# Will this change to a Trainium2 kernel pass its check?

The kernel runs 3 model parts in a row (tinystar, lstm, stablelm) on the 8 cores of one Trainium2 chip. It is written with Tile and Bass and kept as a source tree under src/, which a build step joins into one file. The check builds it, runs it in the instruction-level simulator with the race detector on, and compares the outputs with a reference. The source before the change passes.

## The change

~~~diff
--- a/src/common/exchange.py
+++ b/src/common/exchange.py
@@ -25,14 +25,16 @@
             peer = get_cc_xor_peer_info(arm.logical, 2)
             self.cc.remote_dma(other, mine, remote_sem=sem, pid=peer.peer_pid, routing_id=peer.peer_routing_id, dma_engine_mask=peer.peer_dma_mask)
         self.cc.wait_inc(sem, get_cc_xor_peer_info(0, 2).peer_dma_mask.bit_count(), acquire=[other])
-    def to_first(self, every, mine, slot):
-        sem = self.cc.sems[self.used]
-        self.used += 1
+    def to_first(self, *sends):
+        sems = self.cc.sems[self.used:self.used + len(sends)]
+        self.used += len(sends)
         peers = [get_cc_xor_peer_info(r, r) for r in range(CORES)]
         for arm in self.tc.SwitchCoreId([mybir.EngineType.Pool], n=NODE):
             r = arm.logical % CORES
             peer = get_cc_xor_peer_info(arm.logical, r)
-            self.cc.remote_dma(slot(r), mine, remote_sem=sem, pid=peer.peer_pid, routing_id=peer.peer_routing_id, dma_engine_mask=peer.peer_dma_mask)
-            if r == 0:
-                self.cc.wait_inc(sem, sum(p.peer_dma_mask.bit_count() for p in peers), acquire=[every])
+            for sem, (every, mine, slot) in zip(sems, sends):
+                self.cc.remote_dma(slot(r), mine, remote_sem=sem, pid=peer.peer_pid, routing_id=peer.peer_routing_id,
+                                   dma_engine_mask=peer.peer_dma_mask)
+                if r == 0:
+                    self.cc.wait_inc(sem, sum(p.peer_dma_mask.bit_count() for p in peers), acquire=[every])
 
--- a/src/duet.py
+++ b/src/duet.py
@@ -60,13 +60,13 @@
             (self.product(0), self.drive(2, (2,)), self.first_rows, self.pump(2), self.drive(2, (3,)), self.turned_rows(0), self.turn(4)),
             (self.statistics, self.pump(3), self.drive(3, low + high), self.turn(2)),
             (self.own_columns, self.pump(3), self.qkv(0), self.qkv(1), self.rotate),
-            (self.pump(3), self.queries, self.scores(0), self.product(1), self.scores(1), self.turned_rows(1), self.rows(0, 1)),
-            (self.pump(3), self.scores(2), self.scores(3), self.weigh(0), self.weigh(1), self.rows(2, 3), self.spread(0), self.spread(1)),
-            (self.pump(6), self.qkv(2), self.mixed(0), self.weigh(2), self.weigh(3), self.mixed(1), self.spread(2), self.spread(3), self.product(2)),
+            (self.pump(3), self.queries, self.product(1), self.scores(0), self.scores(1), self.turned_rows(1), self.rows(0)),
+            (self.pump(3), self.rows(1), self.scores(2), self.scores(3), self.weigh(0), self.weigh(1), self.rows(2, 3), self.spread(0), self.spread(1)),
+            (self.pump(4), self.qkv(2), self.mixed(0), self.weigh(2), self.weigh(3), self.mixed(1), self.spread(2), self.spread(3), self.product(2)),
         )
     def sends(self):
         ls, sl, gather = self.ls, self.sl, self.exchange.gather
-        rows = lambda i: lambda: self.outputs.rows(self.exchange, ls, i)
+        rows = lambda i: lambda: self.exchange.to_first(self.outputs.rows(ls, i))
         tokens, store = lambda: self.outputs.tokens(self.exchange, ls), self.outputs
         return ((), (), (lambda: gather(sl.x[:], ls.first[:]),), (), (rows(0),), (), (rows(1), lambda: store.store_rows(0)), (tokens,))
     def run(self, outputs):
@@ -87,18 +87,19 @@
         self.mix()
         for half in range(2):
             self.exchange.gather(sl.mixall[half][:].rearrange("p r u b -> p r (u b)"), sl.mixt[half][:].rearrange("p u b -> p (u b)"))
-        for i in range(2, 4):
-            outputs.rows(self.exchange, ls, i)
+        self.exchange.to_first(*(outputs.rows(ls, i) for i in range(2, 4)))
         outputs.store_tokens()
         for i in range(1, 4):
             outputs.store_rows(i)
         with Section(lanes, "warm") as s:
             warm(s, arena, 0, self.c.ident[:], sl.w[2][:, 0:2, :], 5)
             s.done(s.pe, sl.w[2], self.c.ident)
+        last = []
         for half in range(2):
             output.run(lanes, arena, sl, half)
             rows = slice(half * 64, half * 64 + 64)
-            self.exchange.to_first(sl.y2all[half][rows], sl.y2[half][rows], lambda r: sl.y2all[half][rows, r, :])
+            last.append((sl.y2all[half][rows], sl.y2[half][rows], lambda r, half=half, rows=rows: sl.y2all[half][rows, r, :]))
+        self.exchange.to_first(*last)
         for half in range(2):
             outputs.store_last(sl.y2all[half], half)
     def mix(self):
--- a/src/outputs.py
+++ b/src/outputs.py
@@ -9,9 +9,9 @@
     def buffers(self):
         return [self.y0[:, :, :], *(t[:, :, :] for t in self.y1)]
     def tokens(self, exchange, ls):
-        exchange.to_first(self.y0[:, :, :], ls.y0[:], lambda r: self.y0[:, r, :])
-    def rows(self, exchange, ls, i):
-        exchange.to_first(self.y1[i][:, :, :], ls.y1[i][:].rearrange("b t u -> b (t u)"), lambda r: self.y1[i][:, r, :])
+        exchange.to_first((self.y0[:, :, :], ls.y0[:], lambda r: self.y0[:, r, :]))
+    def rows(self, ls, i):
+        return self.y1[i][:, :, :], ls.y1[i][:].rearrange("b t u -> b (t u)"), lambda r: self.y1[i][:, r, :]
     def store_tokens(self):
         self.nc.sync.dma_start(out=self.outs[0].rearrange("(i c) d -> i c d", c=8), in_=self.y0[:, :, :], max_dma_last_dim=512,
                                cond=self.pid < 1)
--- a/src/stablelm/attend.py
+++ b/src/stablelm/attend.py
@@ -137,6 +137,6 @@
         n = moves.turn(s, self.c, out, [p.mixb[rows, u * P:(u + 1) * P] for u in range(2)], rows)
         s.give(7, s.dve, moves.copy_after(s, s.dve, p.mixt[half][:].rearrange("p u b -> p (u b)"), out, (s.pe, n)))
         s.done(s.pe, p.m1, p.stack, p.mixb, self.c.ident, self.arena.pairs[1], self.arena.pairs[3])
-        s.hand(s.dve, p.mixt[half])
+        s.alone(self.c, s.dve, p.mixt[half])
         s.done(s.dve, p.mix32, p.mixb, p.stat, p.qkv, self.arena.pairs[1], self.arena.pairs[3])
 
--- a/src/stablelm/heads.py
+++ b/src/stablelm/heads.py
@@ -1,6 +1,9 @@
 from src.common import moves, norm
 from src.common.types import P, Alu, Axis
 from src.stablelm.config import BATCH, E, EPS, GROUPS, HEADS, KT, OWN, PER, ROT
+TURNED = (range(0, 5), range(5, 8))
+def twice(h):
+    return (*TURNED[h], *(8 + k for k in TURNED[h]))
 def halves(p):
     x = p.x[:].rearrange("b r n -> b (r n)")
     return [x[:, h * 512:(h + 1) * 512] for h in range(2)]
@@ -11,14 +14,14 @@
     ready = [norm.centre(s, p.xn[:, h * 512:(h + 1) * 512], x, p) for h, x in enumerate(halves(p))]
     s.done(s.dve, p.mv, p.rstd, p.xn, p.x)
     for h, lane in enumerate((s.dve, s.act)):
-        n = norm.turn(s, c, 6 + h, arena.bank16(6 + h), [p.xn[:, k * P:(k + 1) * P] for k in range(4 * h, 4 * h + 4)], ready[h])
+        n = norm.turn(s, c, 6 + h, arena.bank16(6 + h), [p.xn[:, k * P:(k + 1) * P] for k in TURNED[h]], max(ready))
         lane.wait(s.pe, n)
         scaled(s, lane, arena, p, h)
     s.done(s.pe, p.xn, c.ident, arena.pairs[3])
 def scaled(s, lane, arena, p, h):
     ps = arena.bank16(6 + h)
-    for k in (*range(4 * h, 4 * h + 4), *range(8 + 4 * h, 12 + 4 * h)):
-        i = k % 4
+    for k in twice(h):
+        i = k % 8 - TURNED[h][0]
         norm.scale(s, lane, p.ht[:, k, :], ps[:, i * P:(i + 1) * P], p.vec[:, k:k + 1], p.vec[:, KT + k:KT + k + 1])
     s.give(6 + h, lane)
     s.give(("ht", h), lane)
@@ -30,7 +33,7 @@
     ps = arena.bank(bank)[:, 0:OWN]
     for h in range(2):
         s.claim(s.pe, ("ht", h))
-        for k in (*range(4 * h, 4 * h + 4), *range(8 + 4 * h, 12 + 4 * h)):
+        for k in twice(h):
             nc.tensor.matmul(ps, lhsT=p.ht[:, k, :], rhs=p.w[n][:, k, :], start=k == 0, stop=False)
     k = s.pe.mark(nc.tensor.matmul(ps, lhsT=c.ones[:, 0:P], rhs=p.bias[:, cols], start=False, stop=True))
     s.give(p.w[n].name, s.pe, k)
--- a/src/tinystar/layers.py
+++ b/src/tinystar/layers.py
@@ -6,13 +6,13 @@
         project.run(lanes, arena, c, p, l)
         exchange.gather(p.kvall[l][:], p.kv[:])
         if l == 0:
-            start.later(lanes, arena, c, p, gap)
-        attend.run(lanes, arena, c, p, l, stream, (14, 16)[l])
+            start.later(lanes, arena, c, p, stream, 14, gap)
+        attend.run(lanes, arena, c, p, l, stream, (0, 16)[l])
         if l == 0:
             start.second_vectors(lanes, arena, c, p)
             lanes.nc.gpsimd.memset(p.qt[E:E + 1, :, :], 0.0)
         if l == 0:
             ffn.run(lanes, arena, c, p, l, stream, exchange, (1, 1, 0))
         else:
-            ffn.run(lanes, arena, c, p, l, stream, exchange, (2, 0, 0), y, tail, lambda s: keys.turn(s, 14))
+            ffn.run(lanes, arena, c, p, l, stream, exchange, (2, 2, 0), y, tail, lambda s: keys.turn(s, 14))
 
--- a/src/tinystar/start.py
+++ b/src/tinystar/start.py
@@ -52,9 +52,10 @@
         load.first_vectors(s, ins, p, 1, others)
         load.other_vectors(s, ins, p, 1, others)
     return gap
-def later(lanes, arena, c, p, gap):
+def later(lanes, arena, c, p, stream, loads, gap):
     with Section(lanes, "masks") as s:
         masks(s, arena, c, p, gap)
+        stream.pump(s, loads)
         s.done(s.pe, p.mask, c.ident)
 def second_vectors(lanes, arena, c, p):
     with Section(lanes, "vectors") as s:
~~~

## Review

The diff regroups the transposes in heads.py to five and three tiles, joins remote sends under one core switch, moves pump calls, and replaces hand by alone in attend.py. This look reads lines 1-75 of src/stablelm/heads.py: in which order do the two halves write and read ht, and which matmul opens the accumulation group?

~~~text
$ cat -n src/stablelm/heads.py | sed -n '1,75p'
1	from src.common import moves, norm
2	from src.common.types import P, Alu, Axis
3	from src.stablelm.config import BATCH, E, EPS, GROUPS, HEADS, KT, OWN, PER, ROT
4	def halves(p):
5	    x = p.x[:].rearrange("b r n -> b (r n)")
6	    return [x[:, h * 512:(h + 1) * 512] for h in range(2)]
7	def statistics(s, p):
8	    norm.stats(s, halves(p), p, EPS)
9	    s.hand(s.dve, p.x)
10	def turned(s, arena, c, p):
11	    ready = [norm.centre(s, p.xn[:, h * 512:(h + 1) * 512], x, p) for h, x in enumerate(halves(p))]
12	    s.done(s.dve, p.mv, p.rstd, p.xn, p.x)
13	    for h, lane in enumerate((s.dve, s.act)):
14	        n = norm.turn(s, c, 6 + h, arena.bank16(6 + h), [p.xn[:, k * P:(k + 1) * P] for k in range(4 * h, 4 * h + 4)], ready[h])
15	        lane.wait(s.pe, n)
16	        scaled(s, lane, arena, p, h)
17	    s.done(s.pe, p.xn, c.ident, arena.pairs[3])
18	def scaled(s, lane, arena, p, h):
19	    ps = arena.bank16(6 + h)
20	    for k in (*range(4 * h, 4 * h + 4), *range(8 + 4 * h, 12 + 4 * h)):
21	        i = k % 4
22	        norm.scale(s, lane, p.ht[:, k, :], ps[:, i * P:(i + 1) * P], p.vec[:, k:k + 1], p.vec[:, KT + k:KT + k + 1])
23	    s.give(6 + h, lane)
24	    s.give(("ht", h), lane)
25	    s.done(lane, p.ht, p.vec, arena.pairs[3])
26	def project(s, arena, c, p, n):
27	    nc = s.lanes.nc
28	    bank, cols = 6 + n % 2, slice(n * OWN, (n + 1) * OWN)
29	    s.claim(s.pe, bank)
30	    ps = arena.bank(bank)[:, 0:OWN]
31	    for h in range(2):
32	        s.claim(s.pe, ("ht", h))
33	        for k in (*range(4 * h, 4 * h + 4), *range(8 + 4 * h, 12 + 4 * h)):
34	            nc.tensor.matmul(ps, lhsT=p.ht[:, k, :], rhs=p.w[n][:, k, :], start=k == 0, stop=False)
35	    k = s.pe.mark(nc.tensor.matmul(ps, lhsT=c.ones[:, 0:P], rhs=p.bias[:, cols], start=False, stop=True))
36	    s.give(p.w[n].name, s.pe, k)
37	    lane = s.dve if n % 2 else s.act
38	    s.give(bank, lane, moves.copy_after(s, lane, p.qkv[:, cols], ps, (s.pe, k)))
39	    s.give("qkv", lane)
40	    s.hand(s.pe, p.ht)
41	    s.done(s.pe, p.w[n], p.bias, c.ones, arena.pairs[3])
42	    s.done(lane, p.qkv, arena.pairs[3])
43	def rotate(s, p):
44	    nc = s.lanes.nc
45	    x = p.qkv[:, 0:2 * OWN].rearrange("p (h t r) -> p h t r", h=2 * HEADS, r=ROT)[:, :, 0:2, :]
46	    a, b = (p.rot[:, i, :].rearrange("p (h t r) -> p h t r", t=2, r=ROT) for i in range(2))
47	    s.claim(s.dve, "qkv")
48	    s.dve.wait_self()
49	    s.dve.mark(nc.vector.tensor_tensor(a, x, p.cs[:, 0:2, :].unsqueeze(1).to_broadcast([P, 2 * HEADS, 2, ROT]), Alu.mult))
50	    for t in range(2):
51	        one = p.cs[:, 2 + t:3 + t, :].to_broadcast([P, 2 * HEADS, ROT])
52	        s.dve.mark(nc.vector.tensor_tensor(b[:, :, t, :], x[:, :, 1 - t, :], one, Alu.mult))
53	    s.dve.wait_self()
54	    n = s.dve.mark(nc.vector.tensor_tensor(x, a, b, Alu.add))
55	    s.dve.wait_self()
56	    q, k = p.qkv[:, 0:OWN], p.qkv[:, OWN:2 * OWN]
57	    s.dve.mark(nc.vector.tensor_tensor(k, q, k, Alu.mult))
58	    s.dve.wait_self()
59	    s.dve.mark(nc.vector.tensor_reduce(p.stat[:, 7, :], k.rearrange("p (h e) -> p h e", e=E), axis=Axis.X, op=Alu.add))
60	    moves.copy_after(s, s.act, p.qd[:], q, (s.dve, n))
61	    s.done(s.dve, p.qkv, p.rot, p.cs, p.stat)
62	    s.done(s.act, p.qkv, p.qd)
63	def regroup(s, p, ps, values, out, picks, rows=slice(0, P)):
64	    nc, n = s.lanes.nc, rows.stop - rows.start
65	    spread = p.conv[:, picks, 0:n].rearrange("p (c j) -> p c j", j=PER)
66	    cols = n // PER
67	    first = rows.start // PER
68	    wide = values[:, first:first + cols].unsqueeze(2).to_broadcast([P, cols, PER])
69	    k = s.dve.mark(nc.vector.tensor_tensor(spread, wide, p.place[:].unsqueeze(1).to_broadcast([P, cols, PER]), Alu.mult))
70	    s.pe.wait(s.dve, k)
71	    k = s.pe.mark(nc.tensor.matmul(ps[rows, 0:GROUPS], lhsT=p.conv[:, picks, 0:n], rhs=p.quarter[:], start=True, stop=True))
72	    k = moves.copy_after(s, s.dve, out[rows], ps[rows, 0:GROUPS], (s.pe, k))
73	    s.done(s.pe, p.conv, p.quarter)
74	    s.done(s.dve, p.conv, p.place, p.stat)
75	    return k
~~~

Lines 11-25 show both halves centred before any transpose, and line 34 opens the group at k equal to 0. norm.centre, norm.turn and norm.scale are called there, so this look reads src/common/norm.py: what does turn do with more than four pieces, which bank claim guards it, and is the index returned by centre a count on one engine?

~~~text
$ cat -n src/common/norm.py | sed -n '1,60p'
1	from contextlib import nullcontext
2	from src.common import moves
3	from src.common.types import Act, Alu
4	def stats(s, chunks, p, eps):
5	    for i, x in enumerate(chunks):
6	        s.dve.mark(s.lanes.nc.vector.bn_stats(p.st[:, i, :], x))
7	    finish_stats(s, p, eps)
8	def finish_stats(s, p, eps):
9	    nc = s.lanes.nc
10	    s.dve.wait_self()
11	    s.dve.mark(nc.vector.bn_aggr(p.mv[:], p.st[:]))
12	    s.dve.wait_self()
13	    s.dve.mark(nc.vector.tensor_scalar(p.rstd[:], p.mv[:, 1:2], eps, None, Alu.add))
14	    s.hand(s.dve, p.rstd, p.st, p.mv)
15	def power(lanes, c, p, send=None):
16	    with lanes.tc.issue_after(send.ins) if send is not None else nullcontext():
17	        lanes.nc.gpsimd.tensor_tensor(p.rstd[:], p.rstd[:], c.minus_half[:], Alu.pow)
18	def centre(s, out, x, p):
19	    return s.dve.mark(s.lanes.nc.vector.tensor_scalar(out, x, p.mv[:, 0:1], p.rstd[:, 0:1], Alu.subtract, Alu.mult))
20	def turn(s, c, bank, ps, tiles, ready):
21	    s.claim(s.pe, bank)
22	    s.pe.wait(s.dve, ready)
23	    return moves.turn(s, c, ps, tiles)
24	def scale(s, lane, out, ps, gain, bias):
25	    nc = s.lanes.nc
26	    if lane is s.dve:
27	        return lane.mark(nc.vector.tensor_scalar(out, ps, gain, bias, Alu.mult, Alu.add))
28	    return lane.mark(nc.scalar.activation(out, ps, Act.Identity, bias=bias, scale=gain))
~~~

Lines 20-23 and 26-28 of norm.py answer: the claim precedes a wait on a vector count, so max(ready) covers both halves; lines 20-23 hold no piece limit and pass the tiles on to moves.turn. The diff also turns hand into alone; where are turn, alone, hand, done, claim, give, to_first, wait_inc, pump and their callers defined in src?

~~~text
$ grep -rnE 'def (turn|alone|hand|done|claim|give|pump|later|rows|fill|copy_after|bank16)\(|to_first|wait_inc|\.alone\(|\.pump\(|KT =|Exchange\(' src
src/duet.py:12:    def turn(self, n):
src/duet.py:14:    def pump(self, n):
src/duet.py:15:        return lambda s: self.stream.pump(s, n)
src/duet.py:47:    def rows(self, *groups):
src/duet.py:58:            (self.second_drive, self.pump(3), self.drive(1, low), self.turn(4)),
src/duet.py:59:            (self.drive(1, high), self.own_inputs, self.columns, self.pump(3), self.drive(2, low), self.turn(2), self.decode.prepare),
src/duet.py:60:            (self.product(0), self.drive(2, (2,)), self.first_rows, self.pump(2), self.drive(2, (3,)), self.turned_rows(0), self.turn(4)),
src/duet.py:61:            (self.statistics, self.pump(3), self.drive(3, low + high), self.turn(2)),
src/duet.py:62:            (self.own_columns, self.pump(3), self.qkv(0), self.qkv(1), self.rotate),
src/duet.py:63:            (self.pump(3), self.queries, self.scores(0), self.product(1), self.scores(1), self.turned_rows(1), self.rows(0, 1)),
src/duet.py:64:            (self.pump(3), self.scores(2), self.scores(3), self.weigh(0), self.weigh(1), self.rows(2, 3), self.spread(0), self.spread(1)),
src/duet.py:65:            (self.pump(6), self.qkv(2), self.mixed(0), self.weigh(2), self.weigh(3), self.mixed(1), self.spread(2), self.spread(3), self.product(2)),
src/duet.py:101:            self.exchange.to_first(sl.y2all[half][rows], sl.y2[half][rows], lambda r: sl.y2all[half][rows, r, :])
src/outputs.py:12:        exchange.to_first(self.y0[:, :, :], ls.y0[:], lambda r: self.y0[:, r, :])
src/outputs.py:13:    def rows(self, exchange, ls, i):
src/outputs.py:14:        exchange.to_first(self.y1[i][:, :, :], ls.y1[i][:].rearrange("b t u -> b (t u)"), lambda r: self.y1[i][:, r, :])
src/tinystar/config.py:3:KT = D // 128
src/tinystar/start.py:37:        stream.pump(s, 2)
src/tinystar/start.py:55:def later(lanes, arena, c, p, gap):
src/tinystar/ffn.py:71:        stream.pump(s, loads[0])
src/tinystar/ffn.py:79:            s.alone(c, lane, p.ht)
src/tinystar/ffn.py:96:        stream.pump(s, loads[1])
src/tinystar/ffn.py:109:        stream.pump(s, loads[2])
src/tinystar/attend.py:16:    def claim(self, *banks):
src/tinystar/attend.py:66:    def turn(self, g, unit):
src/tinystar/attend.py:133:        stream.pump(s, loads)
src/schedule.py:49:    with Exchange(tc, SENDS, buffers) as exchange:
src/common/norm.py:20:def turn(s, c, bank, ps, tiles, ready):
src/common/moves.py:2:def turn(s, c, out, tiles, rows=slice(0, P)):
src/common/moves.py:12:def copy_after(s, lane, out, in_, *counts):
src/common/arena.py:37:    def bank16(self, i, n=1):
src/common/stream.py:36:    def pump(self, s, n=1):
src/common/order.py:42:    def done(self, lane, *tensors):
src/common/order.py:45:    def hand(self, lane, *tensors, skip=0):
src/common/order.py:47:    def alone(self, c, lane, *tensors):
src/common/order.py:52:    def give(self, what, lane, n=None):
src/common/order.py:54:    def claim(self, lane, *what):
src/common/exchange.py:20:        self.cc.wait_inc(sem, inc, acquire=[every], block_collective=hold)
src/common/exchange.py:27:        self.cc.wait_inc(sem, get_cc_xor_peer_info(0, 2).peer_dma_mask.bit_count(), acquire=[other])
src/common/exchange.py:28:    def to_first(self, every, mine, slot):
(45 lines in all)
~~~

The list places alone, hand, done, give and claim in src/common/order.py lines 42-54, to_first in exchange.py and the pump in stream.py line 36. This look reads order.py: what does alone order that hand did not, and the other way round, and on which section or lane do claims wait?

~~~text
$ cat -n src/common/order.py | sed -n '1,75p'
1	class Lane:
2	    def __init__(self, engine, sem):
3	        self.engine, self.sem, self.n, self.seen = engine, sem, 0, {}
4	    def mark(self, inst, by=1):
5	        inst.then_inc(self.sem, by)
6	        self.n += by
7	        return self.n
8	    def wait(self, other, n):
9	        if n > self.seen.get(other, 0):
10	            self.engine.wait_ge(other.sem, n)
11	            self.seen[other] = n
12	    def wait_self(self):
13	        self.wait(self, self.n)
14	class Lanes:
15	    def __init__(self, tc, dmas):
16	        nc = tc.nc
17	        self.tc, self.nc = tc, nc
18	        self.spare = [tc.alloc_semaphore(f"dma{i}") for i in range(dmas)]
19	        self.pe = Lane(nc.tensor, tc.alloc_semaphore("lane_pe"))
20	        self.act = Lane(nc.scalar, tc.alloc_semaphore("lane_act"))
21	        self.dve = Lane(nc.vector, tc.alloc_semaphore("lane_dve"))
22	        self.pool = Lane(nc.gpsimd, tc.alloc_semaphore("lane_pool"))
23	        self.sp = Lane(nc.sync, None)
24	        self.dmas = []
25	    def dma(self):
26	        lane = Lane(None, self.spare.pop(0))
27	        self.dmas.append(lane)
28	        return lane
29	class Section:
30	    def __init__(self, lanes, name):
31	        self.lanes, self.name, self.keys, self.credits, self.arrivals = lanes, name, {}, {}, {}
32	        self.ends, self.hands, self.banks = {}, [], {}
33	        self.pe, self.act, self.dve, self.pool, self.sp = lanes.pe, lanes.act, lanes.dve, lanes.pool, lanes.sp
34	    def _all(self):
35	        return [self.pe, self.act, self.dve, self.pool, self.sp, *self.lanes.dmas]
36	    def __enter__(self):
37	        for lane in self._all():
38	            lane.n, lane.seen = 0, {}
39	        self.guard = self.lanes.tc.tile_critical(name=self.name, done=self.keys)
40	        self.guard.__enter__()
41	        return self
42	    def done(self, lane, *tensors):
43	        self.banks.update({(lane, t.name): (lane.n, t) for t in tensors if t.name.startswith("banks")})
44	        self.ends.setdefault(lane, {}).update((t.name, t) for t in tensors if not t.name.startswith("banks"))
45	    def hand(self, lane, *tensors, skip=0):
46	        self.hands.append((lane, lane.n + skip, tensors))
47	    def alone(self, c, lane, *tensors):
48	        self.hand(lane, *tensors)
49	        lane.mark(lane.engine.copy(c.spark[:], c.minus_half[:]) if lane is self.act else lane.engine.engine_nop())
50	    def early(self, lane, *tensors):
51	        lane.engine.clobber_nop([lane.engine.lower_ap(t[:]) for t in tensors])
52	    def give(self, what, lane, n=None):
53	        self.credits.setdefault(what, []).append((lane, lane.n if n is None else n))
54	    def claim(self, lane, *what):
55	        for one in what:
56	            for other, n in self.credits.pop(one, ()):
57	                lane.wait(other, n)
58	    def arrived(self, lane, tensor):
59	        for dma, n in self.arrivals.get(tensor.name, ()):
60	            lane.wait(dma, n)
61	    def load(self, lane, out, in_, *tensors, engine=None, run=None):
62	        cap = {"max_dma_last_dim": run} if run else {}
63	        n = lane.mark((engine or self.lanes.nc.sync).dma_start(out=out, in_=in_, **cap), 16)
64	        if tensors:
65	            self.done(lane, *tensors)
66	        return n
67	    def __exit__(self, *args):
68	        if args[0] is None:
69	            for (lane, _), (n, bank) in self.banks.items():
70	                self.keys.setdefault((lane.sem, n), []).append(bank[:])
71	            for lane, n, tensors in self.hands:
72	                self.keys.setdefault((lane.sem, min(n, lane.n)), []).extend(t[:] for t in tensors)
73	            for lane in self._all():
74	                if lane.n:
75	                    self.keys.setdefault((lane.sem, lane.n), []).extend(t[:] for t in self.ends.get(lane, {}).values())
~~~

The same list names stream.pump at src/common/stream.py line 36, and the diff shifts pump counts in duet.py, layers.py and start.py. This look reads stream.py: what does pump issue, on which engine, and which tile releases must already have been emitted before a load takes a slot?

~~~text
$ cat -n src/common/stream.py | sed -n '1,70p'
1	RING = 10
2	RUN, LONG = 512, 1536
3	def split(out, in_, n):
4	    return [(out[:, i:i + n], in_[:, i:i + n]) for i in range(0, out.shape[1], n)]
5	class Load:
6	    def __init__(self, tensor, *copies, run=None):
7	        self.tensor, self.copies, self.names, self.run = tensor, copies, [tensor.name], run
8	    def over(self, *tensors):
9	        self.names += [t.name for t in tensors]
10	        return self
11	class Slots:
12	    def __init__(self, tensors):
13	        self.tensors, self.put, self.got = tensors, 0, 0
14	    def free(self, s, *tensors):
15	        s.hand(s.pe, *tensors)
16	        for t in tensors:
17	            s.give(t.name, s.pe)
18	    def load(self, view, run=RUN):
19	        self.put += 1
20	        t = self.tensors[(self.put - 1) % len(self.tensors)]
21	        return Load(t, *split(t[:], view, 1 if run == RUN else 2), run=run)
22	    def halves(self, low, high, run=RUN):
23	        load, n = self.load(low), 1 if run == RUN else 2
24	        half = load.tensor.shape[0] // 2
25	        return Load(load.tensor, *split(load.tensor[0:half], low, n), *split(load.tensor[half:], high, n), run=run)
26	    def take(self):
27	        self.got += 1
28	        return self.tensors[(self.got - 1) % len(self.tensors)]
29	class Stream:
30	    def __init__(self, lanes):
31	        self.lanes = lanes
32	        self.rings = [lanes.dma() for i in range(RING)]
33	        self.loads, self.sent = [], 0
34	    def add(self, loads):
35	        self.loads += loads
36	    def pump(self, s, n=1):
37	        for load in self.loads[self.sent:self.sent + n]:
38	            lane = self.rings[self.sent % RING]
39	            s.sp.wait(lane, lane.n)
40	            s.claim(s.sp, *load.names)
41	            for out, in_ in load.copies:
42	                s.load(lane, out, in_, run=load.run)
43	            s.hand(lane, load.tensor)
44	            s.arrivals.setdefault(load.tensor.name, []).append((lane, lane.n))
45	            self.sent += 1
~~~

Order.py shows credits live inside one section, and alone adds one counted instruction behind the hand (an engine_nop on a lane other than act); stream.py lines 36-45 show that pump claims the readers credited so far in that section. Moved pumps may overwrite a slot still due for reading. Which sections in duet.py take, free and send which tiles, and in what order?

~~~text
$ cat -n src/duet.py | sed -n '1,80p'
1	from src.common import norm
2	from src.common.order import Section
3	from src.common.types import Act
4	from src.common.warm import warm
5	from src.lstm import cell, project, start, steps
6	from src.stablelm import attend, heads, load, output
7	class Duet:
8	    def __init__(self, lanes, arena, c, ls, sl, keys, stream, exchange, ins, vectors):
9	        self.lanes, self.arena, self.c, self.ls, self.sl, self.stream, self.exchange = lanes, arena, c, ls, sl, stream, exchange
10	        self.keys, self.decode = keys, attend.Decode(lanes.nc, arena, c, sl)
11	        self.own, self.vectors, self.ins = lanes.dma(), vectors, ins
12	    def turn(self, n):
13	        return lambda s: self.keys.turn(s, n)
14	    def pump(self, n):
15	        return lambda s: self.stream.pump(s, n)
16	    def drive(self, i, quarters, step=(0, 1)):
17	        return lambda s: cell.drive(s, self.arena, self.c, self.ls, i, quarters, step)
18	    def second_drive(self, s):
19	        self.drive(0, range(4), (1,))(s)
20	    def columns(self, s):
21	        load.columns(s, self.arena, self.c, self.sl, 4)
22	    def warm(self, n):
23	        def piece(s):
24	            warm(s, self.arena, 5, self.c.ident[:], self.ls.w_back[:, 0, :], n)
25	            s.done(s.pe, self.c.ident)
26	        return piece
27	    def own_inputs(self, s):
28	        project.own_columns(s, self.c, self.ls, s.dve)
29	    def product(self, i):
30	        return lambda s: project.product(s, self.arena, self.c, self.ls, i, 7)
31	    def turned_rows(self, i):
32	        return lambda s: project.turned(s, self.arena, self.c, self.ls, i, 7)
33	    def first_rows(self, s):
34	        project.first_rows(s, self.arena, self.c, self.ls, 6)
35	    def statistics(self, s):
36	        heads.statistics(s, self.sl)
37	    def own_columns(self, s):
38	        load.own_input(s, self.c, self.sl, self.own)
39	    def qkv(self, part):
40	        return lambda s: heads.project(s, self.arena, self.c, self.sl, part)
41	    def rotate(self, s):
42	        heads.rotate(s, self.sl)
43	    def queries(self, s):
44	        heads.spread(s, self.arena, self.c, self.sl, self.decode)
45	    def scores(self, g):
46	        return lambda s: self.decode.scores(s, g)
47	    def rows(self, *groups):
48	        return lambda s: self.decode.rows(s, *groups)
49	    def weigh(self, g):
50	        return lambda s: self.decode.weigh(s, g)
51	    def spread(self, g):
52	        return lambda s: self.decode.spread(s, g)
53	    def mixed(self, g):
54	        return lambda s: self.decode.mix(s, g)
55	    def pieces(self):
56	        low, high = (0, 1), (2, 3)
57	        return (
58	            (self.second_drive, self.pump(3), self.drive(1, low), self.turn(4)),
59	            (self.drive(1, high), self.own_inputs, self.columns, self.pump(3), self.drive(2, low), self.turn(2), self.decode.prepare),
60	            (self.product(0), self.drive(2, (2,)), self.first_rows, self.pump(2), self.drive(2, (3,)), self.turned_rows(0), self.turn(4)),
61	            (self.statistics, self.pump(3), self.drive(3, low + high), self.turn(2)),
62	            (self.own_columns, self.pump(3), self.qkv(0), self.qkv(1), self.rotate),
63	            (self.pump(3), self.queries, self.scores(0), self.product(1), self.scores(1), self.turned_rows(1), self.rows(0, 1)),
64	            (self.pump(3), self.scores(2), self.scores(3), self.weigh(0), self.weigh(1), self.rows(2, 3), self.spread(0), self.spread(1)),
65	            (self.pump(6), self.qkv(2), self.mixed(0), self.weigh(2), self.weigh(3), self.mixed(1), self.spread(2), self.spread(3), self.product(2)),
66	        )
67	    def sends(self):
68	        ls, sl, gather = self.ls, self.sl, self.exchange.gather
69	        rows = lambda i: lambda: self.outputs.rows(self.exchange, ls, i)
70	        tokens, store = lambda: self.outputs.tokens(self.exchange, ls), self.outputs
71	        return ((), (), (lambda: gather(sl.x[:], ls.first[:]),), (), (rows(0),), (), (rows(1), lambda: store.store_rows(0)), (tokens,))
72	    def run(self, outputs):
73	        self.outputs = outputs
74	        lanes, arena, c, ls, sl = self.lanes, self.arena, self.c, self.ls, self.sl
75	        start.send_inputs(ls, self.exchange)
76	        with Section(lanes, "start_state") as s:
77	            start.start_state(s, arena, c, ls)
78	            c.table(s, Act.Exp)
79	            load.small(s, self.ins, sl, self.vectors)
80	            self.keys.turn(s, 6)
~~~

Lines 58-65 of duet.py show pump ahead of qkv and scores in a section, so a load moved into one of those sections is sent before qkv and scores there give their credits. With ffn's counts of 2 and 2 the duet pumps run two loads ahead. In which order are the loads added, and which slots and tensors do they fill and free?

~~~text
$ grep -rnE 'Slots\(|stream\.add|\.add\(|Load\(|\.halves\(|slots\.load|\.load\(|\.take\(\)|\.free\(|\.over\(|loads \+=|heads\.turned|weights\(' src
src/duet.py:86:                    heads.turned(s, arena, c, sl)
src/duet.py:109:            d.new_weights(s, 0)
src/duet.py:116:            d.new_weights(s, 1)
src/tinystar/project.py:21:        last = s.lanes.nc.tensor.matmul(out, lhsT=weights(k), rhs=p.ht[:, k, :], start=k == 0, stop=k == KT - 1)
src/tinystar/project.py:58:        w = p.slots.take()
src/tinystar/project.py:61:        p.slots.free(s, w)
src/tinystar/plan.py:46:        self.slots = Slots([ring.take(f"ts_w{i}", [P, 6, D], BF16) for i in range(7)])
src/tinystar/ffn.py:51:            p.slots.free(s, weights[g - 1])
src/tinystar/ffn.py:67:        w_o = p.slots.take()
src/tinystar/ffn.py:70:        p.slots.free(s, w_o)
src/tinystar/ffn.py:74:    ups, downs = ([p.slots.take() for _ in range(BLOCKS)] for _ in range(2))
src/tinystar/ffn.py:108:        p.slots.free(s, *downs)
src/tinystar/load.py:7:    return s.load(lane, p.tokens[:], view.rearrange("i c d -> i (c d)"), p.tokens)
src/tinystar/load.py:8:def key_value_weights(ins, p, l):
src/tinystar/load.py:10:    return Load(p.wkv[l], (p.wkv[l][:, :, 0:E], view("tinystar_w_k")), (p.wkv[l][:, :, E:P], view("tinystar_w_v")))
src/tinystar/load.py:12:    load = lambda out, in_: s.load(lane, out, in_, engine=engine)
src/tinystar/load.py:22:    load = lambda out, in_: s.load(lane, out, in_)
src/tinystar/load.py:51:    loads = [p.slots.load(view("tinystar_w_q"), LONG), p.slots.halves(w_o[0], w_o[1], LONG)]
src/tinystar/load.py:53:    return loads + [p.slots.load(up[:, :, b * D:(b + 1) * D], run) for b in range(BLOCKS)] + [p.slots.load(down[b], run) for b in range(BLOCKS)]
src/tinystar/load.py:55:    return [key_value_weights(ins, p, l), *blocks(ins, p, l)]
src/schedule.py:24:    w_q, w_k, w_v, w_o = stablelm_load.weights(ins, sl)
src/schedule.py:27:        load.over(sl.keys[i])
src/schedule.py:30:            load.over(slots[slot])
src/schedule.py:34:            load.over(slots[slot])
src/schedule.py:46:    stream.add(all_loads(ins, c, ts, ls, sl))
src/common/stream.py:21:        return Load(t, *split(t[:], view, 1 if run == RUN else 2), run=run)
src/common/stream.py:23:        load, n = self.load(low), 1 if run == RUN else 2
src/common/stream.py:25:        return Load(load.tensor, *split(load.tensor[0:half], low, n), *split(load.tensor[half:], high, n), run=run)
src/common/stream.py:35:        self.loads += loads
src/common/stream.py:42:                s.load(lane, out, in_, run=load.run)
src/common/consts.py:32:        return s.load(self.loaded, self.core[:], self.count[:, bass.ds(self.pid, 1)], self.core, self.count)
src/lstm/load.py:7:    return Load(w, *((w[:, :, q * P:(q + 1) * P], view[:, q, bass.ds(pid, 1), :, :].rearrange("p c k u -> p (c k) u")) for q in range(4)))
src/lstm/load.py:12:    b_in = Load(p.b_in, *((p.b_in[0:1, q * P:(q + 1) * P], bias[:, q, bass.ds(c.pid, 1), :].rearrange("o c u -> o (c u)")) for q in range(4)))
src/lstm/load.py:16:    h0 = [Load(t, (t[:], ins["lstm_h0"][:, i * HID // 2:(i + 1) * HID // 2])) for i, t in enumerate(p.h0)]
src/lstm/load.py:17:    return [gate_columns(c.pid, p.w_back, ins["lstm_w_back"]), gate_columns(c.pid, p.w_in, ins["lstm_w_in"]), *h0, Load(p.c0, (p.c0[:], c0)),
src/lstm/load.py:18:            Load(p.b_row, (p.b_row[:], b_row)), b_in, Load(p.w_own, (p.w_own[:], w_own))]
src/build.py:29:            out.add(n.name)
src/build.py:36:                out.add(n.id)
src/build.py:38:                out.add(n.name)
src/build.py:90:            top and self.strong.add(home)
(51 lines in all)
~~~

The list shows loads collected in src/schedule.py lines 24-46, with over() adding names of slots or of sl.keys to loads, and tinystar taking seven ring slots at plan.py line 46. This look reads schedule.py: what is the exact load order, and which tensor does each position of the stream overwrite?

~~~text
$ cat -n src/schedule.py | sed -n '1,75p'
1	from src.common.arena import Arena
2	from src.common.consts import Consts
3	from src.common.exchange import Exchange
4	from src.common.order import Lanes
5	from src.common.stream import RING, Stream, split
6	from src.duet import Duet
7	from src.outputs import Outputs
8	from src.lstm import load as lstm_load
9	from src.lstm import start as lstm_start
10	from src.lstm.config import STEPS
11	from src.lstm.plan import Plan as LstmPlan
12	from src.stablelm import load as stablelm_load
13	from src.stablelm.keys import Keys
14	from src.stablelm.plan import Plan as StablelmPlan
15	from src.tinystar import layers as tinystar
16	from src.tinystar import load as tinystar_load
17	from src.tinystar.plan import Plan as TinystarPlan
18	SENDS = 2 + 2 * 2 + 2 + STEPS + 1 + 1 + STEPS // 2 + 2 + 2
19	DMAS = RING + 5
20	def all_loads(ins, c, ts, ls, sl):
21	    first, second = tinystar_load.loads(ins, ts, 0), tinystar_load.loads(ins, ts, 1)
22	    keys = stablelm_load.cache(sl.raw, ins["stablelm_k_past"], lambda out, src: split(out, src, 4))
23	    values = stablelm_load.cache(sl.values, ins["stablelm_v_past"], lambda out, src: split(out, src, 4))
24	    w_q, w_k, w_v, w_o = stablelm_load.weights(ins, sl)
25	    slots = ts.slots.tensors
26	    for i, load in enumerate(values[12:]):
27	        load.over(sl.keys[i])
28	    for i, slot in ((0, 5), (2, 2), (4, 3), (6, 4)):
29	        for load in values[i:i + 2]:
30	            load.over(slots[slot])
31	    w_back, w_in, h0a, h0b, c0, b_row, b_in, w_own = lstm_load.loads(ins, c, ls)
32	    for slot, loads in ((0, w_q), (1, w_k), (6, (c0, *w_v))):
33	        for load in loads:
34	            load.over(slots[slot])
35	    return [*first, *second[:3], w_back, w_in, h0a, h0b, b_in, w_own, *second[3:], c0, b_row, *keys[:12], *w_q, *keys[12:], *w_k,
36	            *values[:8], *w_v, *values[8:], *w_o]
37	def run(tc, ins, outs):
38	    nc = tc.nc
39	    arena, lanes = Arena(nc), Lanes(tc, DMAS)
40	    ts, ls, sl = TinystarPlan(arena), LstmPlan(arena), StablelmPlan(arena)
41	    stream = Stream(lanes)
42	    def first(s, c):
43	        tinystar_load.first(s, ins, c, ts, lanes.dma())
44	    c = Consts(lanes, arena, first)
45	    outputs = Outputs(nc, outs, c.pid)
46	    stream.add(all_loads(ins, c, ts, ls, sl))
47	    keys, vectors = Keys(sl), [lanes.dma() for _ in range(2)]
48	    buffers = [*(t[:] for t in (*ts.kvall, *ts.htx, ts.partx, *ls.xt, *ls.state, sl.x, *sl.mixall, *sl.y2all)), *outputs.buffers()]
49	    with Exchange(tc, SENDS, buffers) as exchange:
50	        hand_over = lambda s, ready: lstm_start.turned(s, arena, c, ls, ready)
51	        tinystar.run(lanes, arena, c, ts, stream, exchange, ins, vectors, (ls.b_in, sl.bias), ls.y0, hand_over, keys)
52	        Duet(lanes, arena, c, ls, sl, keys, stream, exchange, ins, vectors[0]).run(outputs)
~~~

Lines 35-36 put keys[12:] after w_q and values[12:] last but w_o, with values[12:] over sl.keys; the earlier pumps reach slot 0 and the sl.raw tiles sooner. Within tinystar, in which section and before or after which take, free, tail and turn does each pump in ffn.py, attend.py and start.py stand?

~~~text
$ grep -rnE 'with Section|slots\.(take|free)|stream\.pump|def run|def queries|BLOCKS =|\b(also|extra|more|turn_keys|tail|after|fill|meanwhile|work|spare|others)\(s|masks\(s|query|queries\(|b == |for .* in .*BLOCKS' src/tinystar
src/tinystar/layers.py:3:def run(lanes, arena, c, p, stream, exchange, ins, vectors, rows, y, tail, keys):
src/tinystar/config.py:5:BLOCKS = UT // KT
src/tinystar/start.py:17:def masks(s, arena, c, p, gap):
src/tinystar/start.py:29:def run(lanes, arena, c, p, stream, ins, vectors, others, rows):
src/tinystar/start.py:35:    with Section(lanes, "start") as s:
src/tinystar/start.py:37:        stream.pump(s, 2)
src/tinystar/start.py:56:    with Section(lanes, "masks") as s:
src/tinystar/start.py:57:        masks(s, arena, c, p, gap)
src/tinystar/start.py:60:    with Section(lanes, "vectors") as s:
src/tinystar/project.py:31:def queries(s, arena, p, l, w, tiles):
src/tinystar/project.py:51:def run(lanes, arena, c, p, l):
src/tinystar/project.py:53:    with Section(lanes, f"project{l}") as s:
src/tinystar/project.py:58:        w = p.slots.take()
src/tinystar/project.py:59:        queries(s, arena, p, l, w, tiles)
src/tinystar/project.py:61:        p.slots.free(s, w)
src/tinystar/ffn.py:51:            p.slots.free(s, weights[g - 1])
src/tinystar/ffn.py:57:def others(s, arena, p, weights, counts):
src/tinystar/ffn.py:63:def run(lanes, arena, c, p, l, stream, exchange, loads, y=None, tail=None, beside=None):
src/tinystar/ffn.py:65:    with Section(lanes, f"out{l}") as s:
src/tinystar/ffn.py:67:        w_o = p.slots.take()
src/tinystar/ffn.py:70:        p.slots.free(s, w_o)
src/tinystar/ffn.py:71:        stream.pump(s, loads[0])
src/tinystar/ffn.py:74:    ups, downs = ([p.slots.take() for _ in range(BLOCKS)] for _ in range(2))
src/tinystar/ffn.py:75:    with Section(lanes, f"norm{l}") as s:
src/tinystar/ffn.py:84:    with Section(lanes, f"up{l}") as s:
src/tinystar/ffn.py:92:        others(s, arena, p, downs, counts)
src/tinystar/ffn.py:96:        stream.pump(s, loads[1])
src/tinystar/ffn.py:98:    with Section(lanes, f"down{l}") as s:
src/tinystar/ffn.py:105:            tail(s, sums)
src/tinystar/ffn.py:108:        p.slots.free(s, *downs)
src/tinystar/ffn.py:109:        stream.pump(s, loads[2])
src/tinystar/attend.py:128:def run(lanes, arena, c, p, l, stream, loads):
src/tinystar/attend.py:129:    with Section(lanes, f"attend{l}") as s:
src/tinystar/attend.py:133:        stream.pump(s, loads)
src/tinystar/load.py:53:    return loads + [p.slots.load(up[:, :, b * D:(b + 1) * D], run) for b in range(BLOCKS)] + [p.slots.load(down[b], run) for b in range(BLOCKS)]
~~~

project.py lines 53-61 free slot 0 before the masks section, and the second pump of ffn.py line 96 stands in section up1. Open there: where is beside, keys.turn(s, 14), run relative to that pump, and does the down section then still read anything positions 36 and 37 overwrite?

~~~text
$ cat -n src/tinystar/ffn.py | sed -n '57,112p'
57	def others(s, arena, p, weights, counts):
58	    for h, (cols, lane) in enumerate(zip(PARTS, (s.act, s.dve))):
59	        out = arena.bank(6 + h)[:, 0:cols.stop - cols.start]
60	        n = s.pe.mark(chain(s, out, p.hid[:, 1], weights, cols, lambda k: s.pe.wait(s.act, counts[1, k]), True))
61	        moves.copy_after(s, lane, p.part[:, cols], out, (s.pe, n))
62	        s.hand(lane, p.part)
63	def run(lanes, arena, c, p, l, stream, exchange, loads, y=None, tail=None, beside=None):
64	    pairs = arena.pairs
65	    with Section(lanes, f"out{l}") as s:
66	        c.table(s, Act.Gelu_apprx_tanh)
67	        w_o = p.slots.take()
68	        residual(s, arena, p, [own(s, arena, c, p, l, p.mix, [w_o], 0, h) for h in range(2)])
69	        statistics(s, arena, c, p, w_o[:, 0, 0:512])
70	        p.slots.free(s, w_o)
71	        stream.pump(s, loads[0])
72	        s.done(s.pe, p.mix, p.rows[l], c.ones, pairs[1], c.ident)
73	    norm.power(lanes, c, p)
74	    ups, downs = ([p.slots.take() for _ in range(BLOCKS)] for _ in range(2))
75	    with Section(lanes, f"norm{l}") as s:
76	        normed(s, arena, c, p, l, G_M, B_M)
77	        warm(s, arena, 0, c.ident[:], ups[0][:, 0, 0:512], 4)
78	        for lane in (s.dve, s.act):
79	            s.alone(c, lane, p.ht)
80	        s.done(s.dve, p.mv, p.rstd, p.xn, p.vec[l], *p.x, pairs[3])
81	        s.done(s.act, p.vec[l], pairs[3], c.spark, c.minus_half)
82	        s.done(s.pe, p.xn, c.ident, pairs[3], ups[0])
83	    exchange.to_peer(p.htx[l][:], p.ht[:])
84	    with Section(lanes, f"up{l}") as s:
85	        if beside:
86	            beside(s)
87	        counts = {}
88	        up(s, arena, p, l, ups, 0, counts)
89	        own(s, arena, c, p, l, p.hid[:, 0], downs, D, 1, lambda k: s.pe.wait(s.act, counts[0, k]), False)
90	        up(s, arena, p, l, ups, 1, counts)
91	        s.hand(s.act, p.hid)
92	        others(s, arena, p, downs, counts)
93	        s.done(s.pe, p.ht, p.htx[l], *downs, p.hid, p.rows[l], c.ones, *pairs)
94	        s.done(s.act, p.vec[l], pairs[0], pairs[2], pairs[3])
95	        s.done(s.dve, pairs[3])
96	        stream.pump(s, loads[1])
97	    exchange.to_peer(p.partx[:], p.part[:])
98	    with Section(lanes, f"down{l}") as s:
99	        own(s, arena, c, p, l, p.hid[:, 0], downs, D, 0, stop=False)
100	        warm(s, arena, 0, c.ident[:], downs[1][:, 0, 0:512], 4)
101	        ends = [s.pe.mark(lanes.nc.tensor.matmul(arena.bank(2 + h)[:, 0:part.stop - part.start], lhsT=c.ident[:], rhs=p.partx[:, part], start=False,
102	                                                 stop=True)) for h, part in enumerate(PARTS)]
103	        sums = residual(s, arena, p, ends, y)
104	        if tail:
105	            tail(s, sums)
106	        else:
107	            statistics(s, arena, c, p, downs[1][:, 0, 0:512])
108	        p.slots.free(s, *downs)
109	        stream.pump(s, loads[2])
110	        s.done(s.pe, p.hid, p.partx, p.rows[l], pairs[1], c.ident, c.ones)
~~~

Line 86 runs beside before the pump at line 96. Open since schedule.py lines 26-27: values 12 and 13 would now load in the section of scores(2) and scores(3). In src/stablelm, how are keys, values and raw placed, and which indices does each step read?

~~~text
$ grep -rnE '\.keys|\.values|\.raw|(keys|values|raw|w|y2|mixt|y2all) = |, "?sl_|def (scores|rows|weigh|mix|prepare|turn|spread|cache|weights)|return \[?Load|for .* in range\(.*\b(BATCH|PAST|16|KEYS)|(BATCH|HEADS|PAST|OWN|KT|GROUPS|PER|E), |^(BATCH|HEADS|PAST|OWN|KT|PER|GROUPS|E) =' src/stablelm
src/stablelm/config.py:1:BATCH, D, HEADS, E, PAST = 128, 2048, 4, 64, 128
src/stablelm/config.py:3:KT = D // 128
src/stablelm/config.py:4:OWN = HEADS * E
src/stablelm/config.py:6:GROUPS, PER = 4, 32
src/stablelm/output.py:3:from src.stablelm.config import KT, OWN
src/stablelm/plan.py:2:from src.stablelm.config import BATCH, CHUNK, GROUPS, HALF, HEADS, KT, OWN, PER, ROT, RUN
src/stablelm/plan.py:8:        self.rows = const.take("sl_rows", [2 * KT, P], BF16)
src/stablelm/plan.py:16:        self.w = [arena.region("ring", skip=skip * KB).take(f"sl_w{n}", [P, KT, OWN], BF16) for n, skip in (("q", 0), ("k", 9), ("v", 54))]
src/stablelm/plan.py:17:        self.w_o = arena.region("ring", skip=9 * KB).take("sl_w_o", [P, KT, OWN], BF16)
src/stablelm/plan.py:18:        keys = arena.region("keys")
src/stablelm/plan.py:19:        self.keys = [keys.take(f"sl_k{i}", [P, CHUNK, P, 2], BF16) for i in range(BATCH // CHUNK)]
src/stablelm/plan.py:20:        keys = arena.region("keys", skip=P)
src/stablelm/plan.py:21:        self.raw = [keys.take(f"sl_raw{i}", [P, CHUNK, RUN], BF16) for i in range(BATCH // CHUNK)]
src/stablelm/plan.py:23:        self.values = [arena.region(name, skip=skip).take(f"sl_v{i}", [P, CHUNK, RUN], BF16) for i, (name, skip) in enumerate(places)]
src/stablelm/plan.py:31:        self.ht = arena.region("act", skip=26112).take("sl_ht", [P, KT, P], BF16)
src/stablelm/plan.py:36:        self.qx = early.take("sl_qx", [P, 2, HEADS, BATCH], BF16)
src/stablelm/plan.py:39:        self.y2all = [late.take(f"sl_y2all{i}", [P, 8, OWN], BF16) for i in range(2)]
src/stablelm/plan.py:42:        self.scores = dead.take("sl_scores", [P, GROUPS, P], F32)
src/stablelm/plan.py:43:        self.back = dead.take("sl_back", [P, GROUPS, P], BF16)
src/stablelm/plan.py:44:        self.weights = dead.take("sl_weights", [P, GROUPS, P], BF16)
src/stablelm/plan.py:49:        self.m1 = late.take("sl_m1", [P, HEADS, P], BF16)
src/stablelm/plan.py:52:        self.mixt = [late.take(f"sl_mixt{i}", [P, 2, P // 2], BF16) for i in range(2)]
src/stablelm/plan.py:53:        self.y2 = [late.take(f"sl_y2{i}", [P, OWN], BF16) for i in range(2)]
src/stablelm/attend.py:3:from src.stablelm.config import CHUNK, E, HEADS, OWN, PARTS, PER, SCALE
src/stablelm/attend.py:15:    def prepare(self, s):
src/stablelm/attend.py:19:    def scores(self, s, g):
src/stablelm/attend.py:23:        for keys in p.keys[PARTS * g:PARTS * (g + 1)]:
src/stablelm/attend.py:26:        for b in range(g * PER, (g + 1) * PER):
src/stablelm/attend.py:27:            keys = p.keys[b // CHUNK]
src/stablelm/attend.py:30:                                        stop=b % PER + t == PER, skip_group_check=True)
src/stablelm/attend.py:33:        for keys in p.keys[PARTS * g:PARTS * (g + 1)]:
src/stablelm/attend.py:35:        s.done(s.pe, p.qx, self.arena.pairs[bank // 2], *p.keys[PARTS * g:PARTS * (g + 1)])
src/stablelm/attend.py:36:    def turned_scores(self, g):
src/stablelm/attend.py:38:    def rows(self, s, *groups):
src/stablelm/attend.py:49:    def weigh(self, s, g):
src/stablelm/attend.py:55:        n = s.dve.mark(nc.vector.tensor_scalar(col(1), col(1), col(0), -SCALE, Alu.max, Alu.mult))
src/stablelm/attend.py:57:        s.act.mark(nc.scalar.activation(p.weights[:, g, :], self.turned_scores(g), Act.Exp, bias=col(1), scale=SCALE, accum_out=col(3)))
src/stablelm/attend.py:63:    def spread(self, s, g):
src/stablelm/attend.py:80:            rows = slice(h * PER, (h + 1) * PER)
src/stablelm/attend.py:85:    def mix(self, s, g):
(66 lines in all)
~~~

plan.py lines 18-21 lay raw and keys in one region, raw P bytes further on, so the two share addresses, and attend.py lines 23-35 bind group g to its own keys; the places of values stay unshown. Keys[12] and keys[13], positions 36 and 37, move into up1 without over names. Which tinystar tiles lie in region keys beside raw 12 and 13?

~~~text
$ grep -rnE 'region\(|places|KB = |"keys"|CHUNK, .*=|self\.(x|hid|part|partx|mask|xn|htx|kvall|wkv|mix|ht|rows|vec|kv|qt) =|, (y|rows|x|part|hid|partx) = ' src
src/tinystar/start.py:31:    gap = arena.region("act", skip=36 * 1024).take("gap", [P, 2 * P], F32)
src/tinystar/project.py:38:            h, rows = 2 * n + half, slice(half * E, (half + 1) * E)
src/tinystar/plan.py:6:        act = arena.region("act")
src/tinystar/plan.py:7:        self.x = [act.take(f"ts_x{h}", [P, part.stop - part.start], F32) for h, part in enumerate(PARTS)]
src/tinystar/plan.py:8:        self.kvall = [act.take("ts_kvall0", [P, 8, P], BF16)]
src/tinystar/plan.py:10:        self.wkv = [act.take("ts_wkv0", [P, KT, P], BF16)]
src/tinystar/plan.py:11:        act = arena.region("act", skip=12 * 1024)
src/tinystar/plan.py:15:        self.xn = act.take("ts_xn", [P, D], BF16)
src/tinystar/plan.py:16:        self.ht = act.take("ts_ht", [P, KT, P], BF16)
src/tinystar/plan.py:17:        self.qt = act.take("ts_qt", [P, GROUPS, 512], BF16)
src/tinystar/plan.py:19:        self.kv = act.take("ts_kv", [P, P], BF16)
src/tinystar/plan.py:28:        self.htx = [arena.place(f"ts_htx{l}", [P, KT, P], BF16, at) for l, at in enumerate(wkv)]
src/tinystar/plan.py:29:        self.part, self.partx = (arena.place(f"ts_{name}", [P, D], BF16, pt + at) for name, at in (("part", 0), ("partx", 2048)))
src/tinystar/plan.py:32:        self.mix = act.take("ts_mix", [P, KT, P], BF16)
src/tinystar/plan.py:33:        self.hid = act.take("ts_hid", [P, 2, UT, P], BF16)
src/tinystar/plan.py:34:        self.tokens = arena.region("act", skip=37 * 1024).take("ts_tokens", [P, D], BF16)
src/tinystar/plan.py:35:        const = arena.region("const", skip=2048)
src/tinystar/plan.py:36:        self.mask = const.take("ts_mask", [P, 2 * P], BF16)
src/tinystar/plan.py:37:        late = arena.region("act", skip=43904)
src/tinystar/plan.py:40:        self.rows = [const.take(f"ts_rows{l}", [P, 2 * D], BF16) for l in range(LAYERS)]
src/tinystar/plan.py:44:        self.vec = [const.take(f"ts_vec{l}", [P, VECTORS], F32) for l in range(LAYERS)]
src/tinystar/plan.py:45:        ring = arena.region("ring")
src/common/arena.py:2:KB = 1024
src/common/arena.py:9:    "keys": (96 * KB + 47616, 64 * KB + 128),
src/common/arena.py:31:    def region(self, name, skip=0):
src/common/consts.py:7:        region = arena.region("const")
src/lstm/plan.py:8:        early = arena.region("act", skip=3072)
src/lstm/plan.py:10:        act = arena.region("act", skip=12 * 1024)
src/lstm/plan.py:15:        act = arena.region("act", skip=36 * 1024)
src/lstm/plan.py:23:        self.y0 = arena.region("act", skip=46080).take("y0", [P, FT * P], BF16)
src/lstm/plan.py:24:        const = arena.region("const", skip=11 * 1024)
src/lstm/plan.py:28:        raw = arena.region("raw")
src/lstm/plan.py:31:        keys = arena.region("keys", skip=60 * 1024 + P)
src/lstm/plan.py:33:        late = arena.region("ring", skip=62 * 1024)
src/stablelm/plan.py:3:KB = 1024
src/stablelm/plan.py:4:VALUES = (("ring", 45 * KB), ("ring", 18 * KB), ("ring", 27 * KB), ("ring", 36 * KB), ("raw", 0), ("ring", 0), ("keys", 0), ("keys", 8 * KB))
src/stablelm/plan.py:7:        const = arena.region("const", skip=14 * KB + 512)
src/stablelm/plan.py:8:        self.rows = const.take("sl_rows", [2 * KT, P], BF16)
src/stablelm/plan.py:9:        self.vec = const.take("sl_vec", [P, 2 * KT], F32)
src/stablelm/plan.py:16:        self.w = [arena.region("ring", skip=skip * KB).take(f"sl_w{n}", [P, KT, OWN], BF16) for n, skip in (("q", 0), ("k", 9), ("v", 54))]
(58 lines in all)
~~~

tinystar/plan.py line 29 places part and partx at pt plus an offset, a base the lines did not show, so their distance from raw 12 and 13 stays open. start.py line 31 puts gap at act plus 36 KB, where lstm/plan.py line 15 also begins, with its tiles unshown. Does the check agree with a forecast of passing while these stay open?

## Verdict

1. heads.py groups transposes five and three. Both centre calls precede the wait on max(ready) (heads.py 11-14, norm.py 20-23). The index k % 8 minus the start gives slots 0-4 and 0-2; k = 0 stays first. norm.py 24-28 takes any k. Closed.
2. The second ffn pump moves two loads into up1. Line 86 of ffn.py runs keys.turn before line 96. keys[12:] have their own raw tiles, but part and partx lie at the unshown base pt and partx is read at line 101. Open; this risk weighs most. An overlap would be a race or bad read; separate places are judged likelier.
3. Later duet loads come earlier. values[12:] lie in the keys region (stablelm/plan.py 4) and are named over sl.keys 0 to 3 (schedule.py 26-27), likely group 0, whose scores(0) ends one section before. Likely safe.
4. Fourteen loads move to masks. Slot 0 is freed in project0 (project.py 58-61). gap at act plus 36 KB against lstm tiles there: open, likely not loaded tiles.
5. rows(1) crosses a section; attend.py 38-48 was unread. Open, likely ordered by the section's done keys.
6. to_first keeps one semaphore per send, and its wait_inc stands in the arm of r == 0; no cycle of waits was seen.
7. alone hands at the same count and, on the vector lane here, adds one marked nop (order.py 47-49); nop completion order was unread, so it stays open, likely safe.

Forecast: passes.

## The check

~~~text
tile_stack_tinystar_lstm_stablelm.py: 35 modules, 1682 lines
Relative error of output 0 in the simulator: 4.565e-03
Relative error of output 1 in the simulator: 4.891e-03
Relative error of output 2 in the simulator: 5.973e-03
1 passed
~~~

## What the pass rests on

The check passed, which left the reasons open. Among the lines read, heads.py's max(ready) is the one wait that the regrouped transposes newly need, because tile 4 lies in the second centred half. Around the call of heads.turned in duet.py, does the section hold any other step that could make the tensor engine wait for the second centre?

~~~text
$ cat -n src/duet.py | sed -n '78,110p'
78	            c.table(s, Act.Exp)
79	            load.small(s, self.ins, sl, self.vectors)
80	            self.keys.turn(s, 6)
81	        for n, (pieces, sends) in enumerate(zip(self.pieces(), self.sends())):
82	            steps.run(lanes, arena, c, ls, n, self.exchange, pieces, sends)
83	            if n == 3:
84	                norm.power(lanes, c, sl, self.exchange.cc.last_trigger)
85	                with Section(lanes, "centre") as s:
86	                    heads.turned(s, arena, c, sl)
87	        self.mix()
88	        for half in range(2):
89	            self.exchange.gather(sl.mixall[half][:].rearrange("p r u b -> p r (u b)"), sl.mixt[half][:].rearrange("p u b -> p (u b)"))
90	        self.exchange.to_first(*(outputs.rows(ls, i) for i in range(2, 4)))
91	        outputs.store_tokens()
92	        for i in range(1, 4):
93	            outputs.store_rows(i)
94	        with Section(lanes, "warm") as s:
95	            warm(s, arena, 0, self.c.ident[:], sl.w[2][:, 0:2, :], 5)
96	            s.done(s.pe, sl.w[2], self.c.ident)
97	        last = []
98	        for half in range(2):
99	            output.run(lanes, arena, sl, half)
100	            rows = slice(half * 64, half * 64 + 64)
101	            last.append((sl.y2all[half][rows], sl.y2[half][rows], lambda r, half=half, rows=rows: sl.y2all[half][rows, r, :]))
102	        self.exchange.to_first(*last)
103	        for half in range(2):
104	            outputs.store_last(sl.y2all[half], half)
105	    def mix(self):
106	        d = self.decode
107	        with Section(self.lanes, "mix") as s:
108	            d.take(s, 0)
109	            d.take(s, 1)
110	            d.new_weights(s, 0)
~~~

norm.turn passes its tiles to moves.turn, listed at src/common/moves.py line 2, and that body was not yet read. Does moves.turn itself wait on the vector lane, or does it go straight to the transposes after the wait that norm.py line 22 makes?

~~~text
$ cat -n src/common/moves.py | sed -n '1,25p'
1	from src.common.types import P
2	def turn(s, c, out, tiles, rows=slice(0, P)):
3	    n, at = rows.stop - rows.start, 0
4	    for t in tiles:
5	        cols = t.shape[-1]
6	        last = s.lanes.nc.tensor.transpose(out[0:cols, at:at + n], t, c.ident[rows, rows])
7	        at += n
8	    return s.pe.mark(last)
9	def copy(s, lane, out, in_):
10	    nc = s.lanes.nc
11	    return lane.mark((nc.scalar.copy if lane is s.act else nc.vector.tensor_copy)(out, in_))
12	def copy_after(s, lane, out, in_, *counts):
13	    for other, n in counts:
14	        lane.wait(other, n)
15	    return copy(s, lane, out, in_)
~~~

duet.py lines 85-86 give heads.turned a section of its own, and moves.py lines 2-8 contain no wait, so within that section's code the vector wait at norm.py line 22 stands alone ahead of the first transposes. With ready[h] back in heads.py and the five and three grouping kept, does the check report tile 4 read before the second centre has written it?

In heads.turned the first group now transposes tiles 0 to 4, and tile 4 is columns 512 to 639 of p.xn, which the second centre writes. max(ready) makes the tensor engine wait for that second centre. With ready[h] the first group waits for the first centre, and moves.turn adds no wait, so the transpose of tile 4 and the second centre's write to p.xn have no order between them. The check should report a data race on sl_xn or bytes not yet written.

~~~diff
--- a/src/stablelm/heads.py
+++ b/src/stablelm/heads.py
@@ -14,7 +14,7 @@
     ready = [norm.centre(s, p.xn[:, h * 512:(h + 1) * 512], x, p) for h, x in enumerate(halves(p))]
     s.done(s.dve, p.mv, p.rstd, p.xn, p.x)
     for h, lane in enumerate((s.dve, s.act)):
-        n = norm.turn(s, c, 6 + h, arena.bank16(6 + h), [p.xn[:, k * P:(k + 1) * P] for k in TURNED[h]], max(ready))
+        n = norm.turn(s, c, 6 + h, arena.bank16(6 + h), [p.xn[:, k * P:(k + 1) * P] for k in TURNED[h]], ready[h])
         lane.wait(s.pe, n)
         scaled(s, lane, arena, p, h)
     s.done(s.pe, p.xn, c.ident, arena.pairs[3])
~~~

The check fails, likely with a RaceCondition between the vector write of the second half of p.xn and the tensor transpose of tile 4, or with a message that those bytes are uninitialized or conflicting.

~~~text
tile_stack_tinystar_lstm_stablelm.py: 35 modules, 1682 lines
E   concourse.bass_interp.WorkerRaceCondition: Worker process crashed during simulation: 1 (exit code 1), 2 (exit code 1), 3 (exit code 1), 5 (exit code 1), 6 (exit code 1), 7 (exit code 1), 8 (exit code 1)
E   Worker 1 raised bass_rust.RaceCondition: Single-core race (core 0)
E   READ(timed_kernel/sl_xn_247) without proper synchronization with prior op WRITE(timed_kernel/sl_xn_247) which is DVE instruction #217, but this READ is only synchronized with DVE instructions through #216.
E   Prior Instruction I-3367 : DVE TensorScalarPtr out=[dt.bfloat16@timed_kernel/sl_xn_247_set+512:[[1024, 128], [1, 512]]] in=[dt.bfloat16@timed_kernel/sl_x_234_set+512:[[1024, 128], [1, 512]], dt.float32@timed_kernel/sl_mv_237_set:[[2, 128], [1, 1]], dt.float32@timed_kernel/sl_rstd_238_set:[[1, 128], [1, 1]]] op0=AluOpType.subtract reverse0=False op1=AluOpType.mult reverse1=False apply_transpose=False is_tensor_scalar_addr=False is_scalar_tensor_tensor=False is_tensor_tensor_scan=False negate_second_output=False  update:S[lane_dve]++1 layer=timed_kernel
E   Current Instruction I-3373 :  PE Matmult wait:S[lane_pe]>=219 out=[dt.bfloat16@banks67_set+512:[[2048, 128], [1, 128]]] in=[dt.bfloat16@timed_kernel/ident_265_set:[[128, 128], [1, 128]], dt.bfloat16@timed_kernel/sl_xn_247_set+512:[[1024, 128], [1, 128]]] start_tensor_calc=True stop_tensor_calc=True is_transpose=True tile_size=(128, 128) tile_position=(0, 0)  update:S[lane_pe]++1 layer=timed_kernel
E   Prior WRITE AP: PhysicalAccessPattern(ap=[[1024, 128], [1, 512]], offset=512, dtype=dt.bfloat16, dynamic_ap_info=None, memref='timed_kernel/sl_xn_247', memsetref='timed_kernel/sl_xn_247_set', shape_register=None, bass_ap=None)
E   Current READ AP: PhysicalAccessPattern(ap=[[1024, 128], [1, 128]], offset=512, dtype=dt.bfloat16, dynamic_ap_info=None, memref='timed_kernel/sl_xn_247', memsetref='timed_kernel/sl_xn_247_set', shape_register=None, bass_ap=None)
E   Shadow view of prior WRITE:1261
E   Shadow view of current READ:1264
E   Prior Instruction Traceback:
E     File "test_sim_stack_tinystar_lstm_stablelm.py", line 1161, in test_tile_stack_tinystar_lstm_stablelm
E       _rtest()
E     File "test_sim_stack_tinystar_lstm_stablelm.py", line 867, in test_tile_stack_tinystar_lstm_stablelm
E       _ret = tile_stack_tinystar_lstm_stablelm_kernel(tc, ins, outs)
E     File "src/main.py:10, in tile_stack_tinystar_lstm_stablelm_kernel
E       schedule__run(tc, ins, outs)
E     File "src/schedule.py:52, in schedule__run
E       duet__Duet(lanes, arena, c, ls, sl, keys, stream, exchange, ins, vectors[0]).run(outputs)
E     File "src/duet.py:86, in run
E       stablelm_heads__turned(s, arena, c, sl)
E     File "src/stablelm/heads.py:14, in stablelm_heads__turned
E       ready = [common_norm__centre(s, p.xn[:, h * 512:(h + 1) * 512], x, p) for h, x in enumerate(stablelm_heads__halves(p))]
E     File "src/common/norm.py:19, in common_norm__centre
E       return s.dve.mark(s.lanes.nc.vector.tensor_scalar(out, x, p.mv[:, 0:1], p.rstd[:, 0:1], common_types__Alu.subtract, common_types__Alu.mult))
E   Current Instruction Traceback:
E     File "test_sim_stack_tinystar_lstm_stablelm.py", line 1161, in test_tile_stack_tinystar_lstm_stablelm
E       _rtest()
E     File "test_sim_stack_tinystar_lstm_stablelm.py", line 867, in test_tile_stack_tinystar_lstm_stablelm
E       _ret = tile_stack_tinystar_lstm_stablelm_kernel(tc, ins, outs)
E     File "src/main.py:10, in tile_stack_tinystar_lstm_stablelm_kernel
E       schedule__run(tc, ins, outs)
E     File "src/schedule.py:52, in schedule__run
E       duet__Duet(lanes, arena, c, ls, sl, keys, stream, exchange, ins, vectors[0]).run(outputs)
E     File "src/duet.py:86, in run
E       stablelm_heads__turned(s, arena, c, sl)
E     File "src/stablelm/heads.py:17, in stablelm_heads__turned
E       n = common_norm__turn(s, c, 6 + h, arena.bank16(6 + h), [p.xn[:, k * common_types__P:(k + 1) * common_types__P] for k in stablelm_heads__TURNED[h]], ready[h])
E     File "src/common/norm.py:23, in common_norm__turn
E       return common_moves__turn(s, c, ps, tiles)
E     File "src/common/moves.py:6, in common_moves__turn
E       last = s.lanes.nc.tensor.transpose(out[0:cols, at:at + n], t, c.ident[rows, rows])
E   caused by RuntimeError: in instruction I-3373: OpDebugInfo(OpDebugInfoData { op_name: None, tensorizer_id: None, filename: Some("tile_stack_tinystar_lstm_stablelm.py"), lineno: Some(262), bass_funcname: Some("common_moves__turn"), kernel_name: Some("test_tile_stack_tinystar_lstm_stablelm:timed_kernel"), 
E   (The other workers' errors are in this exception's `raised`, and on stderr.)
1 failed
~~~

## Why

In src/stablelm/heads.py the first transpose group now takes tiles 0 to 4 of sl_xn, and tile 4 is columns 512 to 639, which the second norm.centre writes. With max(ready), norm.turn makes the tensor engine wait on lane_dve for that second centre, and the check passed. With only ready[h] put back, the check failed with a RaceCondition: the transpose's read at offset 512 was synchronized with DVE through instruction 216, while the write was instruction 217. The runs do not isolate what the moved pumps, the joined to_first sends, the shifted rows or alone rest on. In these runs, the transposes of sl_xn held where each group's wait reached the count of the last centre whose columns it read, and raced where the wait stopped one centre short.

Read before the verdict: src/stablelm/heads.py:1-75, src/common/norm.py:1-60, src/common/order.py:1-75, src/common/stream.py:1-70, src/duet.py:1-80, src/schedule.py:1-75, src/tinystar/ffn.py:57-112.
